# Will this change to a Trainium2 kernel pass its check?

The kernel runs 3 model parts in a row (loftr, wavlm, wan) on the 8 cores of one Trainium2 chip. It is written with Tile and Bass and kept as a source tree under src/, which a build step joins into one file. The check builds it, runs it in the instruction-level simulator with the race detector on, and compares the outputs with a reference. The source before the change passes.

## The change

~~~diff
--- a/src/common/arena.py
+++ b/src/common/arena.py
@@ -32,14 +32,24 @@
     top = max(e for _, e, _ in placed)
     assert top <= SBUF_BYTES, f"the plan needs {top} bytes of a partition"
     return {b.name: s for s, _, b in placed}, top
+class Live(dict):
+    def __init__(self, bufs):
+        super().__init__()
+        self.bufs, self.stage = bufs, "start"
+    def __getitem__(self, name):
+        b = self.bufs.get(name)
+        assert b is None or at(b.first) <= at(self.stage) <= at(b.last), f"{name} in {self.stage}: planned for {b.first} ... {b.last}"
+        return super().__getitem__(name)
 class Arena:
     def __init__(self, tc, pool, psum, bufs):
         self.tc, self.pool, self.banks = tc, pool, psum
         self.bufs = {b.name: b for b in bufs}
         assert len(self.bufs) == len(bufs), "two buffers of one name"
         self.offsets, self.top = place(bufs)
+        self.live = Live(self.bufs)
     def sbuf(self, name, rows=None):
         b = self.bufs[name]
+        assert at(b.first) <= at(self.live.stage) <= at(b.last), f"{name} taken in {self.live.stage}: planned for {b.first} ... {b.last}"
         shape = [rows or b.rows, *b.shape]
         return self.pool.tile(shape, b.dtype, name=name.replace(".", "_"), tag=name, bufs=b.bufs, offset=self.offsets[name])
     def psum(self, shape, dtype=F32, kind="one"):
--- a/src/common/halves.py
+++ b/src/common/halves.py
@@ -2,14 +2,14 @@
 from src.common.types import ALU, BF16
 ROWS = 64
 HALVES = ((0, slice(0, 64)), (1, slice(64, 128)))
-def project(k, ps, lhs, rhs, bias=None):
+def project(k, ps, lhs, rhs, bias=None, stop=True):
     pairs = [([x] * 2, [rhs(i, 0), rhs(i, 1)]) for i, x in enumerate(lhs)]
     if bias:
         pick, row = bias
         pairs.insert(0, ([pick] * 2, [row(0), row(1)]))
     for i, (left, right) in enumerate(pairs):
         for h, p in HALVES:
-            k.nc.tensor.matmul(ps[p, :], left[h], right[h], start=i == 0, stop=i == len(pairs) - 1)
+            k.nc.tensor.matmul(ps[p, :], left[h], right[h], start=i == 0 and bias is not None, stop=stop and i == len(pairs) - 1)
 def stats(k, chunks, eps, name):
     nc = k.nc
     raw = k.small(name + "_raw", [128, len(chunks), nc.vector.BN_STATS_DIM])
--- a/src/common/kernel.py
+++ b/src/common/kernel.py
@@ -11,7 +11,7 @@
         self.arena = Arena(tc, pool, psum, bufs)
         self.scratch = scratch
         self.sbuf, self.psum = self.arena.sbuf, self.arena.psum
-        self.live = {}
+        self.live = self.arena.live
         self.pids = {q: q.partition_id() for q in (self.nc.sync, self.nc.scalar)}
         self.pid = self.pids[self.nc.sync]
         self.exchange = Exchange(self, exchanges)
--- a/src/loftr/attention.py
+++ b/src/loftr/attention.py
@@ -1,4 +1,5 @@
 from src.common.types import ACT, ALU
+from src.common.warm import NS
 from src.loftr.config import FLOOR, PAIRS, TILES, TOKENS
 def by_tile(ap):
     lead = " ".join("abcd"[: len(ap.shape) - 1])
@@ -50,6 +51,7 @@
         a.scores(unit)
     for unit in range(3, 2 * TILES):
         a.scores(unit)
+        k.warm.fill(NS)
         a.values(unit - 3)
         if unit == TILES + 2:
             a.divide(0)
--- a/src/schedule.py
+++ b/src/schedule.py
@@ -48,26 +48,26 @@
     "loftr.kv": (qkv.keys_and_values,),
     "loftr.q": (
         opened("loftr.y"), load("loftr.w_mup", "loftr.w_mdown", "wavlm.w_q", "wavlm.w_k", "wavlm.w_v", "wavlm.w_o"),
-        batch("middle", "sync", wavlm_load.gains, wan_load.memory), qkv.queries, turn_vectors, rope.tables, fill(3),
+        batch("middle", "sync", wavlm_load.gains, wan_load.memory), qkv.queries, fill(6),
     ),
     "loftr.attn": (attention.attend,),
     "loftr.out": (mlp.out_projection,),
     "loftr.up": (tables(GELU), mlp.up),
-    "loftr.down": (mlp.down, tables(LOGS), opened("wavlm.mix"), fill(6)),
+    "loftr.down": (mlp.down, tables(LOGS), opened("wavlm.mix"), turn_vectors, rope.tables, fill(3)),
     "wavlm.qkv": (load("wavlm.w_up", "wavlm.w_down", "wan.w_mod", "wan.w_ck"), wavlm_qkv.qkv, wavlm_out.load_residual),
     "wavlm.attn": (wavlm_attention.attend, mlp.output, opened("wavlm.h2"), load("wan.w_cv"), memory.columns, fill(3)),
     "wavlm.out": (wavlm_out.out_projection,),
     "wavlm.gather": (
         wavlm_out.gather_rows, opened("wavlm.parts"), load("wan.w_q", "wan.w_k", "wan.w_v"), wavlm_out.residual_rows,
-        memory.keys, tables(GELU), fill(2),
+        memory.keys, tables(GELU), fill(1),
     ),
     "wavlm.mlp": (wavlm_mlp.mlp, close, opened("wan.x")),
     "wan.mod": (tables(EXPS), mod.modulation, tables(LOGS)),
-    "wan.memory": (memory.values,),
+    "wan.memory": (fill(2),),
     "wavlm.reduce": (wavlm_mlp.reduce,),
     "wavlm.end": (),
     "wan.x": (enter.enter, opened("wan.stats"), load("wan.w_o")),
-    "wan.values": (fill(6),),
+    "wan.values": (memory.values,),
     "wan.qk": (mod.gains, wan_qkv.inputs, wan_qkv.queries_keys, rope.send_stats, enter.residual),
     "wan.v": (
         memory.scale_keys, memory.send, enter.send_output, close, load("wan.w_cq"), opened("wan.mix"),
@@ -77,7 +77,7 @@
     "wan.attn": (wan_attention.attend, wavlm_mlp.output, opened("wan.h2"), load("wan.w_co", "wan.w_up")),
     "wan.gates": (mod.gates, fill(3)),
     "wan.out": (load("wan.w_down"), wan_out.out_projection),
-    "wan.queries": (cross.queries,),
+    "wan.queries": (cross.queries, wan_out.out_residual),
     "wan.cross": (cross.cross,),
     "wan.crossout": (wan_out.cross_out,),
     "wan.gather": (wan_out.gather_rows, opened("wan.parts"), tables(GELU), fill(4)),
@@ -95,6 +95,7 @@
     ):
         k = Kernel(tc, ins, outs, pool, psum, scratch, PLAN, LOADS, EXCHANGES)
         for stage in STAGES:
+            k.live.stage = stage
             with tc.nc.named_scope(stage):
                 for work in WORK[stage]:
                     work(k)
--- a/src/wan/attention.py
+++ b/src/wan/attention.py
@@ -3,10 +3,11 @@
 from src.common.pipeline import pipelined
 from src.common.softmax import Softmax
 from src.common.types import BF16
+from src.common.warm import NS
 class Attention:
     def __init__(self, k):
         self.k, self.mix, self.soft = k, k.sbuf("wan.mix"), Softmax(k, 1, "wan_soft")
-        self.ps, self.p, self.total, self.pT = {}, {}, {}, {}
+        self.ps, self.p, self.total, self.turned, self.pT = {}, {}, {}, {}, {}
     def scores(self, u):
         k, t, (h, i) = self.k, self.k.live, divmod(u, 4)
         self.ps[u] = ps = k.psum([128, 1, 512])
@@ -22,8 +23,12 @@
             k.nc.tensor.transpose(turned[:, key, :], p[:, 0, key * 128 : (key + 1) * 128], k.consts.ident)
         if i == 0:
             self.pT[h] = k.sbuf("wan.pT")
-        copy = k.nc.vector.tensor_copy if u % 2 else k.nc.scalar.copy
-        copy(self.pT[h][:, :, i * 128 : (i + 1) * 128], turned[:])
+        self.turned[u] = turned
+        k.warm.fill(2 * NS)
+    def copy(self, u):
+        h, i = divmod(u, 4)
+        copy = self.k.nc.scalar.copy if u % 3 else self.k.nc.vector.tensor_copy
+        copy(self.pT[h][:, :, i * 128 : (i + 1) * 128], self.turned.pop(u)[:])
     def values(self, u):
         k, (h, i) = self.k, divmod(u, 4)
         if i < 3:
@@ -33,7 +38,7 @@
         k.nc.scalar.copy(self.mix[:, :, h, :], ps[:].rearrange("p (s t) -> p s t", s=8))
 def attend(k):
     a = Attention(k)
-    pipelined(8, (0, a.scores), (1, a.exponents), (2, a.turn), (4, a.values))
+    pipelined(8, (0, a.scores), (1, a.exponents), (3, a.copy), (2, a.turn), (4, a.values))
     received = k.live["wan.mix_all"][:].rearrange("p (r h) t -> p r (h t)", h=2)
     k.exchange.send(0, SWAP_COLUMNS, a.mix[:].rearrange("p s h t -> p s (h t)"), received)
     k.exchange.close()
--- a/src/wan/cross.py
+++ b/src/wan/cross.py
@@ -3,27 +3,30 @@
 from src.common.norm import inverse_root
 from src.common.pipeline import pipelined
 from src.common.softmax import Softmax
-from src.common.types import ACT, ALU, BF16
+from src.common.types import ACT, ALU, AX
+from src.common.warm import NS
 from src.wan.config import D, EPS, SCALE, TILES
-from src.wan.out import column, project, slots
+from src.wan.out import Project, chunk, column, slots
 def queries(k):
     nc, t = k.nc, k.live
     x2T, cq, t["wan.cqT"] = k.sbuf("wan.x2T"), k.sbuf("wan.cq"), k.sbuf("wan.cqT")
-    for c, copy in enumerate((nc.vector.tensor_copy, nc.scalar.copy)):
-        copy(x2T[:, c, :, :], halves.turn(k, t["wan.x2b"][:, 384 * c : 384 * c + 384], 3)[:])
     sums, gain = k.small("wan_cq_sums", [128, 2]), k.small("wan_cq_gain", [128, TILES])
     nc.vector.tensor_tensor(gain[:], k.vectors["wan_g_cqn"], k.vectors["wan_g_ckn"], ALU.mult)
-    def emit(c, ps):
-        junk, at = k.sbuf("wan.junk"), slice(384 * c, 384 * c + 384)
-        nc.vector.tensor_copy(cq[:, at], ps[:])
-        nc.scalar.activation(junk[:], ps[:], ACT.Square, accum_out=sums[:, c : c + 1])
+    project = Project(k, "cq")
+    for step, copy in enumerate((nc.scalar.copy, nc.scalar.copy)):
+        copy(x2T[:, step, :, :], halves.turn(k, t["wan.x2b"][:, chunk(step)], 3)[:])
+        lhs = [(f, column(x2T, slot)) for slot, f in slots() if slot[0] == step]
+        for c in range(2):
+            ps = project.add(c, lhs, first=step == 0, last=step == 1)
+            if step:
+                nc.vector.tensor_copy(cq[:, chunk(c)], ps[:])
+                nc.scalar.activation(k.sbuf("wan.junk")[:], ps[:], ACT.Square, accum_out=sums[:, c : c + 1])
+    for c in range(2):
         out = halves.by_half(t["wan.cqT"][:, c, :, :])
-        nc.vector.tensor_tensor(out, halves.by_half(halves.turn(k, cq[:, at], 3)[:]), halves.spread(gain[:], 6, 3 * c, 3), ALU.mult)
-    project(k, "cq", [(f, column(x2T, slot)) for slot, f in slots()], emit)
+        nc.vector.tensor_tensor(out, halves.by_half(halves.turn(k, cq[:, chunk(c)], 3)[:]), halves.spread(gain[:], 6, 3 * c, 3), ALU.mult)
     scale, ps = k.small("wan_cq_scale", [128, 1]), k.psum([128, 2])
     nc.tensor.matmul(ps[:], k.consts.pair_mean, sums[:], start=True, stop=True)
-    nc.vector.tensor_copy(sums[:], ps[:])
-    nc.vector.tensor_tensor(scale[:], sums[:, 0:1], sums[:, 1:2], ALU.add)
+    nc.vector.reduce_sum(scale[:], ps[:], axis=AX.X)
     inverse_root(k, scale[:], scale[:], EPS, 2.0 / D)
     nc.vector.tensor_scalar_mul(scale[:], scale[:], SCALE)
     t["wan.cscale"] = scale
@@ -31,7 +34,7 @@
     def __init__(self, k):
         self.k, self.soft = k, Softmax(k, 1, "wan_csoft")
         self.keys = k.live["wan.ck_all"][:].rearrange("p r h m -> p (r h) m")
-        self.ps, self.p, self.total, self.pT, self.out = {}, {}, {}, {}, {}
+        self.ps, self.p, self.total, self.turned, self.pT, self.out = {}, {}, {}, {}, {}, {}
     def heads(self, u):
         c, j = divmod(u, 3)
         return [(h, p, 6 * h + 3 * c + j, (c, j, h)) for h, p in halves.HALVES]
@@ -45,8 +48,11 @@
     def turn(self, u):
         k, p = self.k, self.p.pop(u)
         self.soft.divide(p, self.total.pop(u))
-        self.pT[u] = k.sbuf("wan.cpT")
-        k.nc.vector.tensor_copy(self.pT[u][:], halves.turn(k, p[:, 0, :], 2)[:])
+        self.turned[u] = halves.turn(k, p[:, 0, :], 2)
+        k.warm.fill(NS)
+    def copy(self, u):
+        self.pT[u] = self.k.sbuf("wan.cpT")
+        self.k.nc.scalar.copy(self.pT[u][:], self.turned.pop(u)[:])
     def values(self, u):
         k, (c, j), pT = self.k, divmod(u, 3), self.pT.pop(u)
         if j == 0:
@@ -59,5 +65,5 @@
 def cross(k):
     k.live["wan.cmix"] = k.sbuf("wan.cmix")
     a = Cross(k)
-    pipelined(6, (0, a.scores), (1, a.exponents), (2, a.turn), (3, a.values))
+    pipelined(6, (0, a.scores), (1, a.exponents), (2, a.turn), (2, a.copy), (3, a.values))
 
--- a/src/wan/out.py
+++ b/src/wan/out.py
@@ -9,35 +9,47 @@
 def column(tile, slot):
     c, j, h = slot
     return tile[:, c, j, 64 * h : 64 * h + 64]
-def project(k, name, lhs, emit):
-    w, rows, row = k.live["wan.w_" + name], k.live["wan.rows"], ROW_BIASES.index("b_" + name)
-    for c in range(2):
-        at = [slice(HALF * h + 384 * c, HALF * h + 384 * c + 384) for h in range(2)]
-        ps, bias = k.psum([128, 384]), (row_pick(k, N_ROWS, row, TOKENS), lambda h: rows[0:N_ROWS, at[h]])
-        halves.project(k, ps, [x for _, x in lhs], lambda i, h: w[:, lhs[i][0], at[h]], bias)
-        emit(c, ps)
+class Project:
+    def __init__(self, k, name):
+        self.k, self.w, self.row = k, k.live["wan.w_" + name], ROW_BIASES.index("b_" + name)
+        self.ps = [k.psum([128, 384]), k.psum([128, 384])]
+    def add(self, c, lhs, first=True, last=True):
+        k, at = self.k, [slice(HALF * h + 384 * c, HALF * h + 384 * c + 384) for h in range(2)]
+        rows = k.live["wan.rows"]
+        bias = (row_pick(k, N_ROWS, self.row, TOKENS), lambda h: rows[0:N_ROWS, at[h]]) if first else None
+        halves.project(k, self.ps[c], [x for _, x in lhs], lambda i, h: self.w[:, lhs[i][0], at[h]], bias, stop=last)
+        return self.ps[c]
+def chunk(c):
+    return slice(384 * c, 384 * c + 384)
 def out_projection(k):
     nc, t = k.nc, k.live
     t["wan.x2"], t["wan.x2b"] = x2, x2b = k.sbuf("wan.x2"), k.sbuf("wan.x2b")
-    def emit(c, ps):
-        at = slice(384 * c, 384 * c + 384)
+    project, lhs = Project(k, "o"), [(f, t["wan.mix_all"][:, f, :]) for f in range(TILES)]
+    for c in range(2):
+        at, ps = chunk(c), project.add(c, lhs)
         nc.vector.tensor_tensor(x2[:, at], ps[:], t["wan.gate2"][:, at], ALU.mult)
-        nc.vector.tensor_tensor(x2[:, at], x2[:, at], t["wan.res"][:, at], ALU.add)
-        nc.scalar.copy(x2b[:, at], x2[:, at])
-    project(k, "o", [(f, t["wan.mix_all"][:, f, :]) for f in range(TILES)], emit)
+        nc.vector.tensor_tensor(x2b[:, at], x2[:, at], t["wan.res"][:, at], ALU.add)
+def out_residual(k):
+    for c in range(2):
+        x2 = k.live["wan.x2"][:, chunk(c)]
+        k.nc.vector.tensor_tensor(x2, x2, k.live["wan.res"][:, chunk(c)], ALU.add)
 def cross_out(k):
     nc, t = k.nc, k.live
     t["wan.x3"], t["wan.x3n"] = x3, x3n = k.sbuf("wan.x3"), k.sbuf("wan.x3n")
-    at = [slice(0, 384), slice(384, 768)]
-    lhs = [(f, column(t["wan.cmix"], slot)) for slot, f in slots()]
-    project(k, "co", lhs, lambda c, ps: nc.vector.tensor_tensor(x3[:, at[c]], ps[:], t["wan.x2"][:, at[c]], ALU.add))
-    mean, rstd = halves.stats(k, [x3[:, a] for a in at], EPS, "wan_ln2")
-    for a in at:
-        normalize(k, x3n[:, a], x3[:, a], mean, rstd)
+    project = Project(k, "co")
+    for step in range(2):
+        lhs = [(f, column(t["wan.cmix"], slot)) for slot, f in slots() if slot[0] == step]
+        for c in range(2):
+            ps = project.add(c, lhs, first=step == 0, last=step == 1)
+            if step:
+                nc.vector.tensor_tensor(x3[:, chunk(c)], ps[:], t["wan.x2"][:, chunk(c)], ALU.add)
+    mean, rstd = halves.stats(k, [x3[:, chunk(c)] for c in range(2)], EPS, "wan_ln2")
+    for c in range(2):
+        normalize(k, x3n[:, chunk(c)], x3[:, chunk(c)], mean, rstd)
 def gather_rows(k):
     nc, t, h2 = k.nc, k.live, k.sbuf("wan.h2")
     for c in range(2):
-        ps, tmp = halves.turn(k, t["wan.x3n"][:, 384 * c : 384 * c + 384], 3), k.sbuf("wan.h2t")
+        ps, tmp = halves.turn(k, t["wan.x3n"][:, chunk(c)], 3), k.sbuf("wan.h2t")
         out = halves.by_half(h2[:, c, :].rearrange("p (j c) -> p j c", j=3))
         gain, bias = t["wan.gain4"][:], t["wan.mod"][:, 36:48]
         nc.vector.tensor_tensor(tmp[:], halves.by_half(ps[:]), halves.spread(gain, 6, 3 * c, 3), ALU.mult)
--- a/src/wan/plan.py
+++ b/src/wan/plan.py
@@ -4,10 +4,10 @@
 WEIGHTS = [
     Buf("wan.w_mod", (TILES, 1152), BF16, "loftr.attn", "wan.mod"),
     Buf("wan.w_ck", (TILES, 256), BF16, "loftr.down", "wavlm.gather"),
-    Buf("wan.w_cv", (TILES, 256), BF16, "loftr.down", "wan.memory"),
+    Buf("wan.w_cv", (TILES, 256), BF16, "loftr.down", "wan.values"),
     Buf("wan.w_q", (TILES, 256), BF16, "wavlm.qkv", "wan.qk"),
     Buf("wan.w_k", (TILES, 256), BF16, "wavlm.qkv", "wan.qk"),
-    Buf("wan.w_v", (TILES, 256), BF16, "wavlm.qkv", "wan.v"),
+    Buf("wan.w_v", (TILES, 256), BF16, "wavlm.qkv", "wan.rope"),
     Buf("wan.w_o", (TILES, D), BF16, "wavlm.mlp", "wan.out"),
     Buf("wan.w_cq", (TILES, D), BF16, "wan.qk", "wan.queries"),
     Buf("wan.w_co", (TILES, D), BF16, "wan.attn", "wan.crossout"),
@@ -16,9 +16,9 @@
 ]
 EARLY = [
     Buf("wan.rows", (D,), BF16, "start", "wan.reduce"),
-    Buf("wan.cos_in", (4, 64), BF16, "start", "loftr.q"),
-    Buf("wan.sin_in", (4, 64), BF16, "start", "loftr.q"),
-    Buf("wan.twice", (4, 64, 2), BF16, "start", "loftr.q", bufs=2),
+    Buf("wan.cos_in", (4, 64), BF16, "start", "loftr.down"),
+    Buf("wan.sin_in", (4, 64), BF16, "start", "loftr.down"),
+    Buf("wan.twice", (4, 64, 2), BF16, "start", "loftr.down", bufs=2),
     Buf("wan.cosT", (512,), BF16, "loftr.q", "wan.rope"),
     Buf("wan.sinT", (512,), BF16, "loftr.q", "wan.rope"),
     Buf("wan.mem", (2, D), BF16, "loftr.q", "wavlm.attn"),
@@ -34,22 +34,22 @@
     Buf("wan.cstat", (MEMORY,), F32, "wavlm.gather", "wan.x"),
     Buf("wan.cstat_all", (MEMORY,), F32, "wavlm.mlp", "wan.v"),
     Buf("wan.crk", (MEMORY,), F32, "wan.v", "wan.v"),
-    Buf("wan.ck_all", (8, 2, MEMORY), BF16, "wan.qk", "wan.cross"),
-    Buf("wan.cv_all", (8, 2, 256), BF16, "wan.qk", "wan.cross"),
+    Buf("wan.ck_all", (8, 2, MEMORY), BF16, "wan.x", "wan.cross"),
+    Buf("wan.cv_all", (8, 2, 256), BF16, "wan.x", "wan.cross"),
 ]
 SELF = [
     Buf("wan.xn", (384,), BF16, "wan.x", "wan.x"),
     Buf("wan.x", (3, 128), BF16, "wan.x", "wan.x"),
     Buf("wan.xT", (8, 6 * TOKENS), BF16, "wavlm.mlp", "wan.qk"),
-    Buf("wan.hT", (TILES, 512), BF16, "wan.qk", "wan.v"),
+    Buf("wan.hT", (TILES, 512), BF16, "wan.qk", "wan.rope"),
     Buf("wan.sq", (2, 512), BF16, "wan.qk", "wan.qk", bufs=2),
     Buf("wan.qg", (2, 512), BF16, "wan.qk", "wan.v"),
     Buf("wan.kg", (2, 512), BF16, "wan.qk", "wan.v"),
     Buf("wan.v", (4, 256), BF16, "wan.v", "wan.attn"),
     Buf("wan.stat_q", (4,), F32, "wan.qk", "wan.v"),
     Buf("wan.stat_k", (512,), F32, "wan.qk", "wan.v"),
-    Buf("wan.stat_q_all", (8, 4), F32, "wan.qk", "wan.rope"),
-    Buf("wan.stat_k_all", (512,), F32, "wan.qk", "wan.rope"),
+    Buf("wan.stat_q_all", (8, 4), F32, "wan.x", "wan.rope"),
+    Buf("wan.stat_k_all", (512,), F32, "wan.x", "wan.rope"),
     Buf("wan.rk", (512,), F32, "wan.rope", "wan.rope"),
     Buf("wan.rq", (4,), F32, "wan.rope", "wan.attn"),
     Buf("wan.t1", (512,), BF16, "wan.v", "wan.v", bufs=2),
@@ -59,10 +59,10 @@
     Buf("wan.p", (1, 512), BF16, "wan.attn", "wan.attn", bufs=3),
     Buf("wan.pT", (4, 512), BF16, "wan.attn", "wan.attn", bufs=2),
     Buf("wan.mix", (8, 2, TOKENS), BF16, "wan.attn", "wan.out"),
-    Buf("wan.mix_all", (16, TOKENS), BF16, "wan.attn", "wan.out"),
+    Buf("wan.mix_all", (16, TOKENS), BF16, "wan.v", "wan.out"),
 ]
 CROSS = [
-    Buf("wan.res", (HALF,), BF16, "wan.v", "wan.out"),
+    Buf("wan.res", (HALF,), BF16, "wan.qk", "wan.queries"),
     Buf("wan.x2", (HALF,), F32, "wan.out", "wan.crossout"),
     Buf("wan.x2b", (HALF,), BF16, "wan.out", "wan.queries"),
     Buf("wan.x2T", (2, 3, 128), BF16, "wan.queries", "wan.queries"),
@@ -76,12 +76,12 @@
     Buf("wan.x3n", (HALF,), BF16, "wan.crossout", "wan.gather"),
     Buf("wan.h2t", (3, 2, TOKENS), BF16, "wan.gather", "wan.gather", bufs=2),
     Buf("wan.h2", (2, 6 * TOKENS), BF16, "wan.gather", "wan.up"),
-    Buf("wan.h2a", (8, 6 * TOKENS), BF16, "wan.out", "wan.up"),
-    Buf("wan.h2b", (8, 6 * TOKENS), BF16, "wan.out", "wan.up"),
+    Buf("wan.h2a", (8, 6 * TOKENS), BF16, "wan.attn", "wan.up"),
+    Buf("wan.h2b", (8, 6 * TOKENS), BF16, "wan.attn", "wan.up"),
     Buf("wan.hid", (HTILES, 512), BF16, "wan.up", "wan.down"),
     Buf("wan.part", (4, D), BF16, "wan.down", "wan.reduce"),
-    Buf("wan.parts_a", (2, D), BF16, "wan.up", "wan.reduce"),
-    Buf("wan.parts_b", (2, D), BF16, "wan.up", "wan.reduce"),
+    Buf("wan.parts_a", (2, D), BF16, "wan.gather", "wan.reduce"),
+    Buf("wan.parts_b", (2, D), BF16, "wan.gather", "wan.reduce"),
     Buf("wan.last", (384,), F32, "wan.reduce", "wan.reduce", bufs=2),
     Buf("wan.y", (2, 384), BF16, "wan.reduce", "wan.end"),
     Buf("wan.y_all", (4, D), BF16, "wan.down", "wan.end"),
--- a/src/wavlm/attention.py
+++ b/src/wavlm/attention.py
@@ -2,10 +2,11 @@
 from src.common.pipeline import pipelined
 from src.common.softmax import Softmax
 from src.common.types import BF16
+from src.common.warm import NS
 class Attention:
     def __init__(self, k):
         self.k, self.mix, self.soft = k, k.sbuf("wavlm.mix"), Softmax(k, 2, "wavlm_soft")
-        self.ps, self.p, self.total, self.pT = {}, {}, {}, {}
+        self.ps, self.p, self.total, self.turned, self.pT = {}, {}, {}, {}, {}
     def scores(self, u):
         k, t, (b, i) = self.k, self.k.live, divmod(u, 2)
         self.ps[u] = ps = k.psum([128, 2, 2, 128])
@@ -25,7 +26,11 @@
                 k.nc.tensor.transpose(turned[:, key, head, :], p[:, head, key * 128 : (key + 1) * 128], k.consts.ident)
         if i == 0:
             self.pT[b] = k.sbuf("wavlm.pT")
-        k.nc.scalar.copy(self.pT[b][:, :, :, i, :], turned[:])
+        self.turned[u] = turned
+        k.warm.fill(NS)
+    def copy(self, u):
+        b, i = divmod(u, 2)
+        self.k.nc.scalar.copy(self.pT[b][:, :, :, i, :], self.turned.pop(u)[:])
     def values(self, u):
         k, (b, i) = self.k, divmod(u, 2)
         if i == 0:
@@ -38,7 +43,7 @@
             k.nc.vector.tensor_copy(out, ps[p, head, :].rearrange("p (i m) -> p i m", i=2))
 def attend(k):
     a = Attention(k)
-    pipelined(4, (0, a.scores), (1, a.exponents), (2, a.turn), (3, a.values))
+    pipelined(4, (0, a.scores), (1, a.exponents), (2, a.turn), (2, a.copy), (3, a.values))
     k.exchange.send(0, SWAP_COLUMNS, a.mix[:])
     k.exchange.close()
 
--- a/src/wavlm/plan.py
+++ b/src/wavlm/plan.py
@@ -31,7 +31,7 @@
     Buf("wavlm.part", (4, D), BF16, "wavlm.mlp", "wavlm.reduce"),
     Buf("wavlm.parts", (4, D), BF16, "wavlm.gather", "wavlm.reduce"),
     Buf("wavlm.z2", (HALF,), F32, "wavlm.reduce", "wavlm.end"),
-    Buf("wavlm.y", (HALF,), BF16, "wavlm.end", "wan.v"),
+    Buf("wavlm.y", (HALF,), BF16, "wavlm.reduce", "wan.v"),
     Buf("wavlm.y_all", (4, D), BF16, "wan.x", "wan.attn"),
 ]
 EXCHANGES = {
~~~

## Review

The diff moves turn_vectors and rope.tables from the stage loftr.q to loftr.down and adds stage assertions to the arena. Where is turn_vectors defined, which lines use the tiles it reads and the k.vectors it writes, and in which stages are those tiles planned?

~~~text
$ grep -rnE 'turn_vectors|vectors|VECTORS|\"vec' src
src/wan/cross.py:15:    nc.vector.tensor_tensor(gain[:], k.vectors["wan_g_cqn"], k.vectors["wan_g_ckn"], ALU.mult)
src/wan/config.py:11:COLUMN_VECTORS = (
src/wan/mlp.py:10:    w, bias = t["wan.w_up"], k.vectors["wan_b_up"]
src/wan/mod.py:6:    cond, w = k.vectors["wan_cond"], t["wan.w_mod"]
src/wan/mod.py:16:    nc.vector.tensor_tensor(own[:], ps[:], k.vectors["wan_b_mod"], ALU.add)
src/wan/memory.py:24:        nc.scalar.activation(ck[:, h, :], ps[:], ACT.Identity, bias=k.vectors["wan_b_ck"][:, h : h + 1])
src/wan/qkv.py:24:        bias, gains = k.vectors["wan_b_" + name], k.vectors[f"wan_g_{name}n"]
src/wavlm/config.py:9:COLUMN_VECTORS = (
src/wavlm/mlp.py:11:    up, down, h2T, bias = t["wavlm.w_up"], t["wavlm.w_down"], by_feature(t["wavlm.h2T"], 6), k.vectors["wavlm_b_up"]
src/wavlm/qkv.py:14:        nc.scalar.activation(kp[p, head, :], ps[p, :], ACT.Identity, bias=k.vectors["wavlm_b_k"][p, :])
src/wavlm/qkv.py:17:    nc.vector.tensor_scalar(qT[:], ps[:], k.vectors["wavlm_b_q"], SCALE, op0=ALU.add, op1=ALU.mult)
src/wavlm/out.py:25:    nc.vector.tensor_tensor(tmp[:], halves.by_half(ps[:]), halves.spread(k.vectors["wavlm_g_a"], 3), ALU.mult)
src/wavlm/out.py:26:    nc.vector.tensor_tensor(h2[:], tmp[:], halves.spread(k.vectors["wavlm_b_a"], 3), ALU.add)
src/schedule.py:2:from src.common import consts, vectors, warm
src/schedule.py:10:PLAN = [*consts.BUFS, *warm.BUFS, *vectors.BUFS, *loftr_plan.BUFS, *wavlm_plan.BUFS, *wan_plan.BUFS]
src/schedule.py:36:def vectors_of(bank):
src/schedule.py:37:    return lambda k, b: k.vectors.add(bank, b)
src/schedule.py:38:def turn_vectors(k):
src/schedule.py:39:    k.vectors.turn("later")
src/schedule.py:42:        batch("rows", "sync", loftr_load.rows), batch("first", "scalar", ident, vectors_of("first"), loftr_load.small), tables(LOGS),
src/schedule.py:44:        batch("later", "sync", other_tables, wavlm_load.small, wavlm_load.positions, vectors_of("later"), wan_load.small),
src/schedule.py:51:        batch("middle", "sync", wavlm_load.gains, wan_load.memory), qkv.queries, turn_vectors, rope.tables, fill(3),
src/common/vectors.py:3:from src.loftr.config import COLUMN_VECTORS as LOFTR
src/common/vectors.py:4:from src.wan.config import COLUMN_VECTORS as WAN
src/common/vectors.py:5:from src.wavlm.config import COLUMN_VECTORS as WAVLM
src/common/vectors.py:9:    Buf("vec.rows_first", (128,), BF16, "start", "start"),
src/common/vectors.py:10:    Buf("vec.rows_later", (128,), BF16, "start", "loftr.q"),
src/common/vectors.py:11:    Buf("vec.cols_first", (SIZES["first"],), F32, "start", "loftr.up"),
src/common/vectors.py:12:    Buf("vec.cols_later", (SIZES["later"],), F32, "start", "wan.end"),
src/common/vectors.py:19:        self.banks[bank] = rows, cols = k.sbuf("vec.rows_" + bank), k.sbuf("vec.cols_" + bank)
src/common/kernel.py:6:from src.common.vectors import Vectors
src/common/kernel.py:19:        self.vectors = Vectors(self)
src/loftr/config.py:9:COLUMN_VECTORS = (
src/loftr/mlp.py:23:    gain, bias = k.vectors["loftr_g_m"], k.vectors["loftr_b_m"]
src/loftr/mlp.py:25:    w, bias = t["loftr.w_mup"], k.vectors["loftr_b_mup"]
src/loftr/qkv.py:12:    k.vectors.turn("first")
src/loftr/qkv.py:13:    gain, bias = k.vectors["loftr_g_a"], k.vectors["loftr_b_a"]
src/loftr/qkv.py:37:    elu_plus_one(k, ps, k.vectors["loftr_b_k"], [(kT[:].rearrange("p (k t) -> p k t", k=6), slice(0, 128))], by_token=True)
src/loftr/qkv.py:49:    elu_plus_one(k, ps, k.vectors["loftr_b_q"], [(qp[low, :, 0, :], low), (qp[high, :, 1, :], high)])
~~~

The grep shows Vectors in src/common/vectors.py and vec.rows_later planned from start to loftr.q on line 10, while the diff moves turn_vectors to loftr.down. Through what does turn() in this file reach the rows, and does that path pass the new assertions of Live and Arena.sbuf?

~~~text
$ cat -n src/common/vectors.py | sed -n '1,60p'
1	from src.common.arena import Buf
2	from src.common.types import BF16, F32
3	from src.loftr.config import COLUMN_VECTORS as LOFTR
4	from src.wan.config import COLUMN_VECTORS as WAN
5	from src.wavlm.config import COLUMN_VECTORS as WAVLM
6	BANKS = {"first": LOFTR, "later": WAVLM + WAN}
7	SIZES = {name: sum(e[1] for e in entries) for name, entries in BANKS.items()}
8	BUFS = [
9	    Buf("vec.rows_first", (128,), BF16, "start", "start"),
10	    Buf("vec.rows_later", (128,), BF16, "start", "loftr.q"),
11	    Buf("vec.cols_first", (SIZES["first"],), F32, "start", "loftr.up"),
12	    Buf("vec.cols_later", (SIZES["later"],), F32, "start", "wan.end"),
13	]
14	class Vectors:
15	    def __init__(self, k):
16	        self.k, self.at, self.banks = k, {}, {}
17	    def add(self, bank, batch):
18	        k = self.k
19	        self.banks[bank] = rows, cols = k.sbuf("vec.rows_" + bank), k.sbuf("vec.cols_" + bank)
20	        k.nc.vector.memset(rows[:], 0.0)
21	        at = 0
22	        for name, n, width, own in BANKS[bank]:
23	            src = k.ins[name]
24	            if len(src.shape) == 2:
25	                src = src.rearrange("o c -> (o c)")
26	            src = src.rearrange("(r p) -> r p", p=width)
27	            if own:
28	                src = src[own(k.pids[batch.queue], n), :]
29	            batch.add(rows, rows[at : at + n, 0:width], src)
30	            self.at[name] = (cols, at, n)
31	            at += n
32	    def turn(self, bank):
33	        nc, (rows, cols) = self.k.nc, self.banks.pop(bank)
34	        ps = self.k.psum([128, 128], BF16)
35	        nc.tensor.transpose(ps[:], rows[:], self.k.consts.ident)
36	        nc.vector.tensor_copy(cols[:], ps[:, 0 : SIZES[bank]])
37	    def __getitem__(self, name):
38	        cols, at, n = self.at[name]
39	        return cols[:, at : at + n]
~~~

The grep printed the uses of k.vectors and not how memory is placed; the diff patches src/common/arena.py. How does place() in src/common/arena.py choose offsets from first and last stages, and what does Arena.sbuf hand to the pool?

~~~text
$ cat -n src/common/arena.py | sed -n '1,60p'
1	from dataclasses import dataclass
2	from src.common.stages import at
3	from src.common.types import BF16, F32, PART
4	SBUF_BYTES = 208_000
5	BANK = 2048
6	@dataclass(frozen=True)
7	class Buf:
8	    name: str
9	    shape: tuple
10	    dtype: object
11	    first: str
12	    last: str
13	    bufs: int = 1
14	    rows: int = PART
15	    @property
16	    def bytes(self):
17	        n = 4 if self.dtype == F32 else 2
18	        for d in self.shape:
19	            n *= d
20	        return -(-n // 32) * 32
21	    def meets(self, other):
22	        return at(self.first) <= at(other.last) and at(other.first) <= at(self.last)
23	def place(bufs):
24	    placed = []
25	    for b in sorted(bufs, key=lambda b: (-b.bytes * b.bufs, b.name)):
26	        size, low = b.bytes * b.bufs, 0
27	        for start, end, _ in sorted((s, e, o.name) for s, e, o in placed if b.meets(o)):
28	            if start - low >= size:
29	                break
30	            low = max(low, end)
31	        placed.append((low, low + size, b))
32	    top = max(e for _, e, _ in placed)
33	    assert top <= SBUF_BYTES, f"the plan needs {top} bytes of a partition"
34	    return {b.name: s for s, _, b in placed}, top
35	class Arena:
36	    def __init__(self, tc, pool, psum, bufs):
37	        self.tc, self.pool, self.banks = tc, pool, psum
38	        self.bufs = {b.name: b for b in bufs}
39	        assert len(self.bufs) == len(bufs), "two buffers of one name"
40	        self.offsets, self.top = place(bufs)
41	    def sbuf(self, name, rows=None):
42	        b = self.bufs[name]
43	        shape = [rows or b.rows, *b.shape]
44	        return self.pool.tile(shape, b.dtype, name=name.replace(".", "_"), tag=name, bufs=b.bufs, offset=self.offsets[name])
45	    def psum(self, shape, dtype=F32, kind="one"):
46	        return self.banks.tile(shape, dtype, name="ps_" + kind, tag=kind, **KINDS[kind])
47	KINDS = {"one": dict(offset=0, bufs=7), "warm": dict(offset=7 * BANK, bufs=1)}
~~~

turn("later") takes vec.rows_later from self.banks, so Live never sees the read; place() may give its bytes to any buffer first planned after loftr.q. From that planning rule in the diff and arena.py, what does src/loftr/plan.py plan after loftr.q, and of what size?

~~~text
$ cat -n src/loftr/plan.py | sed -n '1,60p'
1	from src.common.arena import Buf
2	from src.common.types import BF16, F32
3	from src.loftr.config import D, HIDDEN, PAIRS, TILES, TOKENS
4	BUFS = [
5	    Buf("loftr.w_q", (6, D), BF16, "start", "loftr.q"),
6	    Buf("loftr.w_k", (6, D), BF16, "start", "loftr.kv"),
7	    Buf("loftr.w_v", (6, D), BF16, "start", "loftr.kv"),
8	    Buf("loftr.w_o", (6, D), BF16, "start", "loftr.out"),
9	    Buf("loftr.w_mup", (6, HIDDEN), BF16, "start", "loftr.up"),
10	    Buf("loftr.w_mdown", (12, D), BF16, "start", "loftr.down"),
11	    Buf("loftr.rows", (D,), BF16, "start", "loftr.down"),
12	    Buf("loftr.causal", (16,), BF16, "start", "loftr.attn"),
13	    Buf("loftr.x", (D,), BF16, "start", "loftr.out", rows=TOKENS),
14	    Buf("loftr.xn", (D,), BF16, "loftr.norm", "loftr.norm", rows=TOKENS),
15	    Buf("loftr.hT", (6, TOKENS), BF16, "loftr.norm", "loftr.q"),
16	    Buf("loftr.z", (6, TOKENS), F32, "loftr.kv", "loftr.q", bufs=2),
17	    Buf("loftr.e", (6, TOKENS), F32, "loftr.kv", "loftr.q", bufs=2),
18	    Buf("loftr.qp", (PAIRS, 2, TOKENS), BF16, "start", "loftr.attn"),
19	    Buf("loftr.kT", (PAIRS * TOKENS,), BF16, "loftr.kv", "loftr.q"),
20	    Buf("loftr.v", (D,), BF16, "loftr.kv", "loftr.q", rows=TOKENS),
21	    Buf("loftr.kT_in", (8, PAIRS * TOKENS), BF16, "start", "loftr.attn"),
22	    Buf("loftr.v_all", (TILES, D), BF16, "start", "loftr.attn"),
23	    Buf("loftr.s", (TILES, 2, 3, 2, TOKENS), BF16, "loftr.attn", "loftr.attn"),
24	    Buf("loftr.root", (3, 2, TOKENS), F32, "loftr.attn", "loftr.attn", bufs=2),
25	    Buf("loftr.mixT", (PAIRS, TOKENS), BF16, "loftr.attn", "loftr.out"),
26	    Buf("loftr.x2", (D,), F32, "loftr.out", "loftr.down", rows=TOKENS),
27	    Buf("loftr.x2n", (D,), BF16, "loftr.out", "loftr.up", rows=TOKENS),
28	    Buf("loftr.h2T", (6, TOKENS), BF16, "loftr.up", "loftr.up"),
29	    Buf("loftr.zh", (6, TOKENS), F32, "loftr.up", "loftr.up", bufs=2),
30	    Buf("loftr.hid", (12, TOKENS), BF16, "loftr.up", "loftr.down"),
31	    Buf("loftr.y", (D,), BF16, "loftr.down", "wavlm.attn", rows=TOKENS),
32	    Buf("loftr.yT", (6, 64), BF16, "loftr.down", "wavlm.qkv"),
33	    Buf("loftr.y_all", (TILES, D), BF16, "loftr.q", "wavlm.attn"),
34	]
35	EXCHANGES = {"loftr.kv": ("loftr.kT_in", "loftr.v_all"), "loftr.y": ("wavlm.hT", "loftr.y_all")}
~~~

arena.py showed the placement by size and stage but not all the sizes. Which Buf lines and which constants of src/ go into the list that place() sorts?

~~~text
$ grep -rnE 'Buf\("(wavlm|vec|const|warm|ident|exchange|softmax|small)|^(D|HALF|TILES|TOKENS|HTILES|MEMORY|N_ROWS|PAIRS|HEADS|KEYS|SEQ|FF)\b|^STAGES' src
src/wan/config.py:2:D, HALF = 1536, 768
src/wan/config.py:3:TILES = 12
src/wan/config.py:4:HEADS = 12
src/wan/config.py:5:TOKENS = 64
src/wan/config.py:6:MEMORY = 256
src/wan/config.py:20:N_ROWS = 6
src/wavlm/config.py:2:D, HALF = 768, 384
src/wavlm/config.py:4:TOKENS = 64
src/wavlm/plan.py:5:    Buf("wavlm.w_q", (6, 128), BF16, "start", "wavlm.qkv"),
src/wavlm/plan.py:6:    Buf("wavlm.w_k", (6, 128), BF16, "start", "wavlm.qkv"),
src/wavlm/plan.py:7:    Buf("wavlm.w_v", (6, 128), BF16, "start", "wavlm.qkv"),
src/wavlm/plan.py:8:    Buf("wavlm.w_o", (6, D), BF16, "loftr.q", "wavlm.out"),
src/wavlm/plan.py:9:    Buf("wavlm.w_up", (6, HIDDEN), BF16, "loftr.attn", "wavlm.mlp"),
src/wavlm/plan.py:10:    Buf("wavlm.w_down", (3, D), BF16, "loftr.attn", "wavlm.mlp"),
src/wavlm/plan.py:11:    Buf("wavlm.rows", (D,), BF16, "start", "wavlm.reduce"),
src/wavlm/plan.py:12:    Buf("wavlm.gains", (4, HALF), BF16, "loftr.q", "wavlm.end"),
src/wavlm/plan.py:13:    Buf("wavlm.pos", (2, 2, 256), BF16, "start", "wavlm.attn"),
src/wavlm/plan.py:14:    Buf("wavlm.x", (HALF,), BF16, "wavlm.qkv", "wavlm.out"),
src/wavlm/plan.py:15:    Buf("wavlm.hT", (8, 6 * TOKENS), BF16, "loftr.q", "wavlm.qkv"),
src/wavlm/plan.py:16:    Buf("wavlm.hTv", (6, 512), BF16, "wavlm.qkv", "wavlm.qkv"),
src/wavlm/plan.py:17:    Buf("wavlm.qT", (512,), BF16, "wavlm.qkv", "wavlm.attn"),
src/wavlm/plan.py:18:    Buf("wavlm.kp", (2, 512), BF16, "start", "wavlm.attn"),
src/wavlm/plan.py:19:    Buf("wavlm.v", (4, 128), BF16, "wavlm.qkv", "wavlm.attn"),
src/wavlm/plan.py:20:    Buf("wavlm.p", (2, 256), BF16, "wavlm.attn", "wavlm.attn", bufs=2),
src/wavlm/plan.py:21:    Buf("wavlm.pT", (2, 2, 2, 128), BF16, "wavlm.attn", "wavlm.attn", bufs=2),
src/wavlm/plan.py:22:    Buf("wavlm.mix", (8, TOKENS), BF16, "wavlm.attn", "wavlm.out"),
src/wavlm/plan.py:23:    Buf("wavlm.mix_all", (8, TOKENS), BF16, "loftr.down", "wavlm.out"),
src/wavlm/plan.py:24:    Buf("wavlm.z", (HALF,), F32, "wavlm.out", "wavlm.gather"),
src/wavlm/plan.py:25:    Buf("wavlm.xn", (HALF,), BF16, "wavlm.out", "wavlm.gather"),
src/wavlm/plan.py:26:    Buf("wavlm.x1", (HALF,), F32, "wavlm.gather", "wavlm.reduce"),
src/wavlm/plan.py:27:    Buf("wavlm.t", (3, 2, TOKENS), BF16, "wavlm.gather", "wavlm.gather"),
src/wavlm/plan.py:28:    Buf("wavlm.h2", (3, 2, TOKENS), BF16, "wavlm.gather", "wavlm.mlp"),
src/wavlm/plan.py:29:    Buf("wavlm.h2T", (8, 6 * TOKENS), BF16, "wavlm.attn", "wavlm.mlp"),
src/wavlm/plan.py:30:    Buf("wavlm.hid", (3, 512), BF16, "wavlm.mlp", "wavlm.mlp"),
src/wavlm/plan.py:31:    Buf("wavlm.part", (4, D), BF16, "wavlm.mlp", "wavlm.reduce"),
src/wavlm/plan.py:32:    Buf("wavlm.parts", (4, D), BF16, "wavlm.gather", "wavlm.reduce"),
src/wavlm/plan.py:33:    Buf("wavlm.z2", (HALF,), F32, "wavlm.reduce", "wavlm.end"),
src/wavlm/plan.py:34:    Buf("wavlm.y", (HALF,), BF16, "wavlm.end", "wan.v"),
src/wavlm/plan.py:35:    Buf("wavlm.y_all", (4, D), BF16, "wan.x", "wan.attn"),
src/common/stages.py:1:STAGES = (
(53 lines in all)
~~~

The diff patches src/schedule.py, and the grep shows turn_vectors there from line 38 and batch from line 42. In which order are the stages of work issued, and what stands between loftr.q and loftr.down?

~~~text
$ cat -n src/schedule.py | sed -n '1,79p'
1	from concourse import mybir
2	from src.common import consts, vectors, warm
3	from src.common.kernel import Kernel
4	from src.common.stages import STAGES
5	from src.loftr import attention, load as loftr_load, mlp, plan as loftr_plan, qkv
6	from src.wan import attention as wan_attention, cross, enter, load as wan_load, memory, mlp as wan_mlp, mod
7	from src.wan import out as wan_out, plan as wan_plan, qkv as wan_qkv, rope
8	from src.wavlm import attention as wavlm_attention, load as wavlm_load, mlp as wavlm_mlp, out as wavlm_out
9	from src.wavlm import plan as wavlm_plan, qkv as wavlm_qkv
10	PLAN = [*consts.BUFS, *warm.BUFS, *vectors.BUFS, *loftr_plan.BUFS, *wavlm_plan.BUFS, *wan_plan.BUFS]
11	LOADS = [*loftr_load.LOADS, *wavlm_load.LOADS, *wan_load.LOADS]
12	EXCHANGES = {**loftr_plan.EXCHANGES, **wavlm_plan.EXCHANGES, **wan_plan.EXCHANGES}
13	ORDERED = {getattr(mybir.EngineType, e) for e in ("SP", "PE", "DVE", "Activation")}
14	def load(*names):
15	    return lambda k: k.stream.issue(*names)
16	def opened(name):
17	    return lambda k: k.exchange.open(name)
18	def fill(us):
19	    return lambda k: k.warm.fill(int(us * 1000))
20	def tables(set_name):
21	    return lambda k: k.nc.scalar.preload_act_table_set(set_name)
22	LOGS, EXPS, GELU = "natural_log_exp_and_others", "exp_and_others", "gelu_apprx_tanh_and_others"
23	def batch(name, queue, *adders):
24	    def issue(k):
25	        b = k.batch(getattr(k.nc, queue), name)
26	        for add in adders:
27	            add(k, b)
28	        b.issue()
29	    return issue
30	def close(k):
31	    k.exchange.close()
32	def ident(k, b):
33	    k.consts.add_first(b)
34	def other_tables(k, b):
35	    k.consts.add_later(b)
36	def vectors_of(bank):
37	    return lambda k, b: k.vectors.add(bank, b)
38	def turn_vectors(k):
39	    k.vectors.turn("later")
40	WORK = {
41	    "start": (
42	        batch("rows", "sync", loftr_load.rows), batch("first", "scalar", ident, vectors_of("first"), loftr_load.small), tables(LOGS),
43	        load("loftr.w_k", "loftr.w_v", "loftr.w_q", "loftr.w_o"),
44	        batch("later", "sync", other_tables, wavlm_load.small, wavlm_load.positions, vectors_of("later"), wan_load.small),
45	        opened("loftr.kv"), fill(8),
46	    ),
47	    "loftr.norm": (qkv.norm,),
48	    "loftr.kv": (qkv.keys_and_values,),
49	    "loftr.q": (
50	        opened("loftr.y"), load("loftr.w_mup", "loftr.w_mdown", "wavlm.w_q", "wavlm.w_k", "wavlm.w_v", "wavlm.w_o"),
51	        batch("middle", "sync", wavlm_load.gains, wan_load.memory), qkv.queries, turn_vectors, rope.tables, fill(3),
52	    ),
53	    "loftr.attn": (attention.attend,),
54	    "loftr.out": (mlp.out_projection,),
55	    "loftr.up": (tables(GELU), mlp.up),
56	    "loftr.down": (mlp.down, tables(LOGS), opened("wavlm.mix"), fill(6)),
57	    "wavlm.qkv": (load("wavlm.w_up", "wavlm.w_down", "wan.w_mod", "wan.w_ck"), wavlm_qkv.qkv, wavlm_out.load_residual),
58	    "wavlm.attn": (wavlm_attention.attend, mlp.output, opened("wavlm.h2"), load("wan.w_cv"), memory.columns, fill(3)),
59	    "wavlm.out": (wavlm_out.out_projection,),
60	    "wavlm.gather": (
61	        wavlm_out.gather_rows, opened("wavlm.parts"), load("wan.w_q", "wan.w_k", "wan.w_v"), wavlm_out.residual_rows,
62	        memory.keys, tables(GELU), fill(2),
63	    ),
64	    "wavlm.mlp": (wavlm_mlp.mlp, close, opened("wan.x")),
65	    "wan.mod": (tables(EXPS), mod.modulation, tables(LOGS)),
66	    "wan.memory": (memory.values,),
67	    "wavlm.reduce": (wavlm_mlp.reduce,),
68	    "wavlm.end": (),
69	    "wan.x": (enter.enter, opened("wan.stats"), load("wan.w_o")),
70	    "wan.values": (fill(6),),
71	    "wan.qk": (mod.gains, wan_qkv.inputs, wan_qkv.queries_keys, rope.send_stats, enter.residual),
72	    "wan.v": (
73	        memory.scale_keys, memory.send, enter.send_output, close, load("wan.w_cq"), opened("wan.mix"),
74	        lambda k: rope.turn(k, "k"), lambda k: rope.turn(k, "q"), lambda k: wan_qkv.values(k, (0, 1)),
75	    ),
76	    "wan.rope": (rope.apply_rms, lambda k: wan_qkv.values(k, (2, 3))),
77	    "wan.attn": (wan_attention.attend, wavlm_mlp.output, opened("wan.h2"), load("wan.w_co", "wan.w_up")),
78	    "wan.gates": (mod.gates, fill(3)),
79	    "wan.out": (load("wan.w_down"), wan_out.out_projection),
~~~

schedule.py puts attention.attend of loftr.attn between loftr.q and loftr.down, and src/loftr/plan.py line 23 plans loftr.s for loftr.attn alone, so it does not meet vec.rows_later. Which constants and which remaining Buf lines decide whether place() puts vec.rows_later inside loftr.s?

~~~text
$ grep -rnE '^(D|TILES|TOKENS|HIDDEN|PAIRS|HTILES|NS|PART|FLOOR)\b[A-Z_, ]* = |Buf\("(c|warm|i|k|wan\.(g|m[eo]|a|k|q|cos|sin|xT|hT|w_(up|down)))|^    \"?(start|loftr|wavlm|wan)\S*\",' src
src/wan/config.py:2:D, HALF = 1536, 768
src/wan/config.py:3:TILES = 12
src/wan/config.py:5:TOKENS = 64
src/wan/config.py:7:HIDDEN, HTILE, HTILES = 560, 112, 5
src/wan/plan.py:14:    Buf("wan.w_up", (TILES, HIDDEN), BF16, "wan.attn", "wan.up"),
src/wan/plan.py:15:    Buf("wan.w_down", (HTILES, D), BF16, "wan.out", "wan.down"),
src/wan/plan.py:19:    Buf("wan.cos_in", (4, 64), BF16, "start", "loftr.q"),
src/wan/plan.py:20:    Buf("wan.sin_in", (4, 64), BF16, "start", "loftr.q"),
src/wan/plan.py:22:    Buf("wan.cosT", (512,), BF16, "loftr.q", "wan.rope"),
src/wan/plan.py:23:    Buf("wan.sinT", (512,), BF16, "loftr.q", "wan.rope"),
src/wan/plan.py:24:    Buf("wan.mem", (2, D), BF16, "loftr.q", "wavlm.attn"),
src/wan/plan.py:25:    Buf("wan.memT", (TILES, MEMORY), BF16, "wavlm.attn", "wan.values"),
src/wan/plan.py:27:    Buf("wan.mod_own", (9,), F32, "wan.mod", "wan.x"),
src/wan/plan.py:28:    Buf("wan.mod", (72,), F32, "wavlm.mlp", "wan.reduce"),
src/wan/plan.py:29:    Buf("wan.gate2", (HALF,), F32, "wan.gates", "wan.out"),
src/wan/plan.py:30:    Buf("wan.gate5", (HALF,), F32, "wan.gates", "wan.reduce"),
src/wan/plan.py:43:    Buf("wan.xT", (8, 6 * TOKENS), BF16, "wavlm.mlp", "wan.qk"),
src/wan/plan.py:44:    Buf("wan.hT", (TILES, 512), BF16, "wan.qk", "wan.v"),
src/wan/plan.py:46:    Buf("wan.qg", (2, 512), BF16, "wan.qk", "wan.v"),
src/wan/plan.py:47:    Buf("wan.kg", (2, 512), BF16, "wan.qk", "wan.v"),
src/wan/plan.py:57:    Buf("wan.qT", (2, 512), BF16, "wan.v", "wan.attn"),
src/wan/plan.py:58:    Buf("wan.kT", (2, 512), BF16, "wan.v", "wan.attn"),
src/wavlm/config.py:2:D, HALF = 768, 384
src/wavlm/config.py:4:TOKENS = 64
src/wavlm/config.py:5:HIDDEN = 384
src/common/stages.py:2:    "start", "loftr.norm", "loftr.kv", "loftr.q", "loftr.attn", "loftr.out", "loftr.up", "loftr.down",
src/common/stages.py:3:    "wavlm.qkv", "wavlm.attn", "wavlm.out", "wavlm.gather", "wavlm.mlp", "wan.mod", "wan.memory",
src/common/stages.py:4:    "wavlm.reduce", "wavlm.end", "wan.x", "wan.values", "wan.qk", "wan.v", "wan.rope", "wan.attn", "wan.gates",
src/common/stages.py:5:    "wan.out", "wan.queries", "wan.cross", "wan.crossout", "wan.gather", "wan.up", "wan.down", "wan.reduce", "wan.end",
src/common/warm.py:3:BUFS = [Buf("warm", (512,), BF16, "start", "wan.end")]
src/common/warm.py:4:NS = 213
src/common/consts.py:8:    Buf("consts", (sum(COLUMNS.values()),), BF16, "start", "wan.end"),
src/common/consts.py:9:    Buf("ident", (128,), BF16, "start", "wan.end"),
src/common/consts.py:10:    Buf("const_values", (8,), F32, "start", "wan.end"),
src/common/types.py:8:PART = 128
src/loftr/config.py:1:D = 768
src/loftr/config.py:3:PAIRS = 6
src/loftr/config.py:4:TILES = 5
src/loftr/config.py:5:TOKENS = 80
src/loftr/config.py:6:HIDDEN = 1536
(41 lines in all)
~~~

Arena.sbuf hands pool.tile an explicit offset, so what comes of an overlap is settled by the library and not by the arena; those lines do not show how. Which files and lines in lib/concourse handle a new tile placed over the bytes of an older tile, by release, wait or refusal?

~~~text
$ grep -rnE 'overlap|offset: int \| None|offset=None|released|def tile\(|deadlock|Deadlock' lib/concourse
(library or docs, not printed)
~~~

Printed sizes give loftr.s 5*2*3*2*80*2 = 9600 bytes from offset 64512 (27648+18432+18432), and vec.rows_later likely within it at 73728 (64512+3840+3840+1536). Consts was not sized. The library grep named scheduler lines, not the rule for overlap; which docs lines state what pool.tile does with an explicit offset?

~~~text
$ grep -rnE 'offset=|explicit offset|pinned|same bytes|share.{0,30}bytes|slot.{0,40}(release|wait)|releas.{0,40}(slot|tile)' docs
(library or docs, not printed)
~~~

The docs grep points to docs/trainium-docs/programming-models/02-tile.md lines 48 to 65: tiles with offsets may overlap, and Tile adds waits for a first write. For a tile written earlier on those bytes, is the new tile's first write held until all later reads end?

~~~text
$ cat -n docs/trainium-docs/programming-models/02-tile.md | sed -n '44,68p'
(library or docs, not printed)
~~~

The overlap of vec.rows_later with loftr.s hangs on consts.BUFS, whose grep line printed sum(COLUMNS.values()) without the numbers. Does src/common/consts.py give a consts tile below 9600 bytes, so that loftr.s keeps offset 64512?

~~~text
$ cat -n src/common/consts.py | sed -n '1,40p'
1	import numpy as np
2	import ml_dtypes
3	from src.common.arena import Buf
4	from src.common.types import BF16, CHUNK, CORES, F32, PART
5	VALUES = (1e-5, 1e-6)
6	COLUMNS = {"flip": 128, "turn": 128, "ones": 128, "fold": 256}
7	BUFS = [
8	    Buf("consts", (sum(COLUMNS.values()),), BF16, "start", "wan.end"),
9	    Buf("ident", (128,), BF16, "start", "wan.end"),
10	    Buf("const_values", (8,), F32, "start", "wan.end"),
11	    Buf("ones32", (128,), F32, "start", "wan.rope"),
12	    Buf("pair_mean", (128,), F32, "start", "wan.crossout"),
13	]
14	def tables():
15	    p = np.arange(PART)
16	    out = {"flip": np.eye(PART)[::-1], "ones": np.ones((PART, PART))}
17	    turn = np.zeros((PART, PART))
18	    turn[1::2, 0::2] -= np.eye(PART // 2)
19	    turn[0::2, 1::2] += np.eye(PART // 2)
20	    out["turn"] = turn
21	    fold = np.zeros((PART, 4, 64))
22	    for t in range(4):
23	        fold[p, t, 4 * (p % CHUNK) + t] = 1
24	    out["fold"] = fold.reshape(PART, 256)
25	    return out
26	def pair_mean():
27	    eye = np.eye(64)
28	    return (0.5 * np.block([[eye, eye], [eye, eye]])).astype(np.float32)
29	def causal_table():
30	    key, own = np.arange(PART)[None, :, None], np.arange(CHUNK)[None, None, :]
31	    return (key <= CHUNK * np.arange(CORES)[:, None, None] + own).astype(ml_dtypes.bfloat16)
32	class Consts:
33	    def __init__(self, k):
34	        self.k, self.all, self.pair_mean = k, k.sbuf("consts"), k.sbuf("pair_mean")
35	        self.ident_tile, at = k.sbuf("ident"), 0
36	        self.ident = self.ident_tile[:]
37	        for name, width in COLUMNS.items():
38	            setattr(self, name, self.all[:, at : at + width])
39	            at += width
40	        self.values = k.sbuf("const_values")
~~~

The diff adds k.warm.fill in src/loftr/attention.py after a.scores in the second loop of attend, and src/loftr/plan.py line 23 names loftr.s for that stage. Which engines first write loftr.s there, in which stage, and on which engines does turn("later") then stand behind them?

~~~text
$ cat -n src/loftr/attention.py | sed -n '1,62p'
1	from src.common.types import ACT, ALU
2	from src.loftr.config import FLOOR, PAIRS, TILES, TOKENS
3	def by_tile(ap):
4	    lead = " ".join("abcd"[: len(ap.shape) - 1])
5	    return ap.rearrange(f"{lead} (j t) -> {lead} j t", t=TILES)
6	def flat(ap):
7	    return ap.rearrange("p n h (j t) -> p (n h j) t", t=TILES)
8	class Attention:
9	    def __init__(self, k):
10	        self.k, self.s, self.sums = k, k.sbuf("loftr.s"), {}
11	        self.keys = k.live["loftr.kT_in"][:].rearrange("p r i -> p (r i)")
12	    def scores(self, unit):
13	        k, (half, i) = self.k, divmod(unit, TILES)
14	        nc, mask, qp = k.nc, k.live["loftr.causal"], k.live["loftr.qp"]
15	        ps = k.psum([128, 3, 2, 16, TILES - i])
16	        for n in range(3):
17	            pair = 3 * half + n
18	            nc.tensor.matmul(ps[:, n, :, :, :], self.keys[:, pair * TILES + i :: PAIRS * TILES], by_tile(qp[:, pair, :, :])[:, :, :, i:], start=True, stop=True)
19	        out = by_tile(self.s[:, i, half, :, :, :])
20	        diag_out, diag = (x[:, :, :, :, c].rearrange("p n h j -> p (n h) j") for x, c in ((out, i), (ps, 0)))
21	        nc.vector.tensor_tensor(diag_out, diag, mask[:].unsqueeze(1).to_broadcast([128, 6, 16]), ALU.mult)
22	        if i < TILES - 1:
23	            rest_out, rest = (x.rearrange("p n h j t -> p (n h j) t") for x in (out[:, :, :, :, i + 1 :], ps[:, :, :, :, 1:]))
24	            nc.scalar.copy(rest_out, rest)
25	    def values(self, unit):
26	        k, (half, i) = self.k, divmod(unit, TILES)
27	        nc, v_all = k.nc, k.live["loftr.v_all"]
28	        if i == 0:
29	            self.sums[half] = k.psum([128, 3, 2, TOKENS]), k.psum([128, 3, 2, TOKENS])
30	        mix, total = self.sums[half]
31	        flags = dict(stop=i == TILES - 1, skip_group_check=True)
32	        for n in range(3):
33	            pair = 3 * half + n
34	            rhs = by_tile(self.s[:, i, half, n, :, :])[:, :, :, i:]
35	            nc.tensor.matmul(by_tile(mix[:, n, :, :])[:, :, :, i:], v_all[:, i, pair * 128 : (pair + 1) * 128], rhs, start=i + n == 0, **flags)
36	        out, rhs = flat(total[:])[:, :, i:], flat(self.s[:, i, half, :, :, :])[:, :, i:]
37	        nc.tensor.matmul(out, k.consts.ones, rhs, start=i == 0, **flags)
38	    def divide(self, half):
39	        k, (mix, total) = self.k, self.sums[half]
40	        root, mixT = k.sbuf("loftr.root"), k.live["loftr.mixT"]
41	        k.nc.scalar.activation(root[:], total[:], ACT.Ln, bias=k.consts.value(FLOOR))
42	        k.nc.scalar.activation(root[:], root[:], ACT.Exp, scale=-1.0)
43	        for head, p in ((0, slice(0, 64)), (1, slice(64, 128))):
44	            out = mixT[p, 3 * half : 3 * half + 3, :]
45	            k.nc.vector.tensor_tensor(out, mix[p, :, head, :], root[p, :, head, :], ALU.mult)
46	def attend(k):
47	    k.live["loftr.mixT"] = k.sbuf("loftr.mixT")
48	    a = Attention(k)
49	    for unit in range(3):
50	        a.scores(unit)
51	    for unit in range(3, 2 * TILES):
52	        a.scores(unit)
53	        a.values(unit - 3)
54	        if unit == TILES + 2:
55	            a.divide(0)
56	    for unit in range(2 * TILES - 3, 2 * TILES):
57	        a.values(unit)
58	    a.divide(1)
~~~

attention.py shows nc.vector.tensor_tensor and nc.scalar.copy writing loftr.s in scores; consts is 640*2 = 1280 bytes, below 9600. 02-tile.md says that, for tiles placed with offset=, a first write on shared bytes waits for the last use of tiles written there earlier. Does the changed kernel meet a cycle between that wait and the order of PE?

## Verdict

1. The diff moves turn_vectors from loftr.q to loftr.down, but src/common/vectors.py line 10 still ends vec.rows_later at loftr.q. turn() takes the tile from self.banks, so Live does not see it.
2. Placement, from the printed sizes: wan.w_mod takes 0 to 27648, loftr.w_mdown ends at 46080, loftr.w_mup at 64512. loftr.s (9600 bytes, loftr.attn) takes 64512 to 74112. loftr.w_k, w_q and w_v fill 0 to 27648 beforehand. loftr.e and loftr.z (3840 each) and loftr.v (1536) reach 73728, so vec.rows_later (256) likely takes 73728 to 73984, inside loftr.s.
3. Before, the transpose in turn() preceded attention.attend, so the bytes were free.
4. Now loftr.s's first write, nc.vector.tensor_tensor in scores (attention.py line 21), must wait for the last use of vec.rows_later: the tensor-engine transpose at vectors.py line 35. That stands behind the matmuls of values, which read loftr.s. schedule.py line 13 lists PE and DVE in ORDERED, likely keeping program order. The cycle is DVE write, PE transpose, PE values, DVE write.
5. Open, not read: the PSUM slots of Project and the split turn/copy, the earlier exchange tiles, memory.values in wan.values, and rope.tables, whose input plans were extended. The diff gives halves.project start=True only with a bias.
6. The cycle weighs most: Tile's scheduler likely stops with a deadlock.

Forecast: deadlock.

## The check

~~~text
tile_stack_loftr_wavlm_wan.py: 44 modules, 1581 lines
E   concourse.bass_interp.DeadlockException: Deadlock detected!
E   Tile loftr_s_482 (needed by I-487, InstTensorTensor from src/loftr/attention.py:22) is waiting for a slot of tag 'loftr.s' of pool 'arena' (bufs=1); live tiles on the bytes of that tag's free slots: vec_rows_later_178.
E   If tiles on the same bytes must be live at the same time, give one of them other bytes, for example with offset= or a larger ring window.
Core 0 deadlocked waiting for tile slot loftr_s_482 (space=SB, bytes=1228800, tag=Some("loftr.s_arena_95")) in I-487
(cores stuck: [0]; every core's waits and its program are in check.log)
1 failed
~~~

## Finding the cause

The build answered that a cycle is met: loftr_s_482 waits for a slot while vec_rows_later_178 is live on its bytes, at src/loftr/attention.py:22. This patch follows the moved turn_vectors with the plan of vec.rows_later. Does the kernel build and pass once those bytes stay its own until loftr.down?

The message names loftr_s_482, needed by the InstTensorTensor at src/loftr/attention.py:22, and the live tile vec_rows_later_178 on its bytes. The change to src/schedule.py moved turn_vectors from loftr.q to loftr.down, but src/common/vectors.py line 10 still plans vec.rows_later only up to loftr.q. place() in src/common/arena.py therefore lets loftr.s, planned for loftr.attn, share its bytes. The first write of loftr.s must wait for the last use of vec.rows_later, the transpose in Vectors.turn at line 35, which now comes after attention.attend in program order and behind matmuls that read loftr.s. Live misses it because turn takes the tile from self.banks.

~~~diff
--- a/src/common/vectors.py
+++ b/src/common/vectors.py
@@ -7,7 +7,7 @@
 SIZES = {name: sum(e[1] for e in entries) for name, entries in BANKS.items()}
 BUFS = [
     Buf("vec.rows_first", (128,), BF16, "start", "start"),
-    Buf("vec.rows_later", (128,), BF16, "start", "loftr.q"),
+    Buf("vec.rows_later", (128,), BF16, "start", "loftr.down"),
     Buf("vec.cols_first", (SIZES["first"],), F32, "start", "loftr.up"),
     Buf("vec.cols_later", (SIZES["later"],), F32, "start", "wan.end"),
 ]
~~~

The build likely passes loftr.attn, since vec.rows_later then meets loftr.s and place() gives them separate bytes. The 256 bytes likely fit the plan. The rest of the change was not fully read, so a pass is likely but not certain.

~~~text
tile_stack_loftr_wavlm_wan.py: 44 modules, 1581 lines
Relative error of output 0 in the simulator: 3.023e-03
Relative error of output 1 in the simulator: 8.205e-03
Relative error of output 2 in the simulator: 7.841e-03
1 passed
~~~

## Why

The change to src/schedule.py moved turn_vectors from loftr.q to loftr.down, while src/common/vectors.py line 10 still planned vec.rows_later only to loftr.q. That plan did not meet the plan of loftr.s, so place() was free to give both the same bytes. Vectors.turn takes the rows from self.banks, so Live did not see the late read. The build stopped in a deadlock: loftr_s_482, needed at src/loftr/attention.py:22, waited while vec_rows_later_178 was live on its bytes. The transpose that reads those rows is issued behind the matmuls of attention.attend that read loftr.s; the message does not print that side. Extending that one plan to loftr.down made the check pass. In these runs the build stopped when vec.rows_later was read after its last planned stage, with loftr.s on its bytes, and the check passed when the plan reached that read.

Read before the verdict: src/common/vectors.py:1-60, src/common/arena.py:1-60, src/loftr/plan.py:1-60, src/schedule.py:1-79, docs/trainium-docs/programming-models/02-tile.md:44-68, src/common/consts.py:1-40, src/loftr/attention.py:1-62.
